# Will this change to a Trainium2 kernel pass its check?

The kernel runs 3 model parts in a row (gemma, jetmoe, whisper) on the 8 cores of one Trainium2 chip. It is written with Tile and Bass and kept as a source tree under src/, which a build step joins into one file. The check builds it, runs it in the instruction-level simulator with the race detector on, and compares the outputs with a reference. The source before the change passes.

## The change

~~~diff
--- a/src/gemma/order.py
+++ b/src/gemma/order.py
@@ -138,12 +138,12 @@
             yield
 def output(k, first):
     k.free("w2", "wr")
-    k.y_mine = [k.tile("w2", f"y_mine{t}", [P, COLS]) for t in range(NT)]
+    k.y_mine = [k.tile("w2", f"y_mine{t}", [P, COLS]) for t in range(NT - 1)]
+    k.row["z"] = k.tile("w2", "row_z", [P, P], F32)
     k.y_all = [k.tile("w2", f"y{t}", [P, N_CORES, COLS], at=GEMMA_Y[0] - GEMMA["w2"][0] + t * 2 * D) for t in range(NT)]
-    k.zg = [k.tile("wr", f"zg{t}", [P, COLS], F32) for t in range(2)]
-    k.zg += [k.tile("wr", "zg2", [P, COLS], F32, at=0), k.tile("wr", "zg3", [P, COLS])]
+    k.zg = [k.tile("wr", f"zg{t}", [P, COLS], F32) for t in range(NT - 1)] + [k.tile("wr", "zg3", [P, COLS])]
     k.zg_all = k.tile("wr", "zg_all", [P, N_CORES, COLS])
-    k.row["z"], k.rows["z"] = (k.tile("wr", n, [P, P], F32) for n in ("row_z", "rows_z"))
+    k.rows["z"] = k.tile("wr", "rows_z", [P, P], F32)
     k.ex_out = Exchange(k.net, [tile[:] for tile in (*k.y_all, k.rows["z"], k.zg_all)], sends=9, lanes=9, stream="out")
     products = [down(k, t) for t in range(NT)]
     run(products[0], 1)
@@ -159,12 +159,13 @@
         if t == 2:
             send_residual(k, 3)
         if t == 3:
+            finish(k, 0)
             finish(k, 1)
             k.ex_out.release(k.x1)
         yield
         run(products[t], 1)
-        if t > 1:
-            finish(k, 2 * t - 4)
+        if t == 3:
+            finish(k, 2)
         run(products[t])
     yield
     share(k, 3, "z")
--- a/src/jetmoe/order.py
+++ b/src/jetmoe/order.py
@@ -50,7 +50,6 @@
         pick_mine(k)
         weigh_rows(k)
     else:
-        sum_squares(k, 0)
         overflow_flag(k)
         weigh_turn(k)
         load_slots_in_use(k)
@@ -60,11 +59,12 @@
     transpose_half(k, b, 1, "scalar")
     gather_tile(k, b)
 def last_tiles(k):
-    sum_squares(k, 1)
-    norm_scales(k, 0)
+    sum_squares(k, 0)
     gather_tile(k, 2)
     transpose_half(k, 2, 0, "vector")
     transpose_half(k, 2, 1, "scalar")
+    sum_squares(k, 1)
+    norm_scales(k, 0)
     gather_tile(k, 3)
     for b in (2, 3):
         sum_squares(k, b)
--- a/src/schedule.py
+++ b/src/schedule.py
@@ -31,7 +31,6 @@
             jetmoe.load_routed(j, 1)
         else:
             jetmoe.route(j, t)
-    gemma.store(g, 0)
     run(tail, 1)
     jetmoe.tile_ahead(j, 0, between=lambda: run(tail, 1))
     jetmoe.tile_ahead(j, 1)
@@ -40,7 +39,7 @@
     jetmoe.last_tiles(j)
     run(tail)
     jetmoe.connect(j)
-    for t in (1, 2, 3):
+    for t in range(4):
         gemma.store(g, t)
     jetmoe.load_shared_down(j)
     jetmoe.load_routed(j, 3)
~~~

## Review

In output() of src/gemma/order.py the diff drops one y_mine tile in region w2, gives zg2 its own place in wr, moves row_z from wr to w2, and moves the finish(0) call; other hunks move sum_squares and norm_scales calls in src/jetmoe/order.py and the store(0) call in src/schedule.py. This read starts from the first hunk: what do output() and the code around it allocate, run and finish, and in which order?

~~~text
$ cat -n src/gemma/order.py | sed -n '118,185p'
118	    k.free("wo")
119	    load_down(k, [("wo", 8)])
120	    send_hidden(k, 0, 0, 0)
121	    send_hidden(k, 0, 1, 1)
122	    play((u[3], 1), s[2], u[2])
123	    send_hidden(k, 0, 2, 2)
124	    play((u[3], 1), (s[3], 1), (u[3], 1), s[3], u[3])
125	    send_hidden(k, 0, 3, 3)
126	    k.free("w0")
127	    load_down(k, [("w0", 21)])
128	def other_groups(k):
129	    for n in range(NT, NG * NT):
130	        g, t = divmod(n, NT)
131	        if n >= len(k.hid_mine):
132	            k.ex_hid.release(k.hid_mine[n % len(k.hid_mine)])
133	        gate_up_pipeline(k, g, t, n)
134	        send_hidden(k, g, t, n)
135	        if n == 7:
136	            k.free("w1")
137	            load_down(k, [("w1", 7)])
138	            yield
139	def output(k, first):
140	    k.free("w2", "wr")
141	    k.y_mine = [k.tile("w2", f"y_mine{t}", [P, COLS]) for t in range(NT)]
142	    k.y_all = [k.tile("w2", f"y{t}", [P, N_CORES, COLS], at=GEMMA_Y[0] - GEMMA["w2"][0] + t * 2 * D) for t in range(NT)]
143	    k.zg = [k.tile("wr", f"zg{t}", [P, COLS], F32) for t in range(2)]
144	    k.zg += [k.tile("wr", "zg2", [P, COLS], F32, at=0), k.tile("wr", "zg3", [P, COLS])]
145	    k.zg_all = k.tile("wr", "zg_all", [P, N_CORES, COLS])
146	    k.row["z"], k.rows["z"] = (k.tile("wr", n, [P, P], F32) for n in ("row_z", "rows_z"))
147	    k.ex_out = Exchange(k.net, [tile[:] for tile in (*k.y_all, k.rows["z"], k.zg_all)], sends=9, lanes=9, stream="out")
148	    products = [down(k, t) for t in range(NT)]
149	    run(products[0], 1)
150	    k.hidden_sent = next(products[0])
151	    yield
152	    run(products[0])
153	    for t in (1, 2, 3):
154	        run(products[t], 1)
155	        share(k, t - 1, "z")
156	        if t == 1:
157	            k.ex_hid.settle()
158	            k.ex.settle()
159	        if t == 2:
160	            send_residual(k, 3)
161	        if t == 3:
162	            finish(k, 1)
163	            k.ex_out.release(k.x1)
164	        yield
165	        run(products[t], 1)
166	        if t > 1:
167	            finish(k, 2 * t - 4)
168	        run(products[t])
169	    yield
170	    share(k, 3, "z")
171	    send_unscaled(k, 3)
172	    yield
173	    yield from finish_here(k, 3, first)
174	    k.ex_out.settle()
175	def handed(k):
176	    return Handed([tile[:].rearrange("p r c -> p (r c)") for tile in k.y_all])
~~~

Lines 139-174 show output() placing four y_mine tiles in region w2, zg0 and zg1 in wr with zg2 at offset 0, and finish(0) after product 2 starts. The change drops y_mine[3] and moves row_z to w2. Which lines read or write y_mine, zg, row["z"], and which name GEMMA and GEMMA_Y?

~~~text
$ grep -rnE 'y_mine|\bzg|\.row\b|\.rows\b|GEMMA\b|GEMMA_Y|\bCOLS =|def (finish|share|send_unscaled|finish_here|down|store|tile|free)\b' src
src/jetmoe/down.py:56:        nc.tensor.wait_ge(p.rows[g - 1], 2)
src/jetmoe/down.py:68:    copy(nc, name, dst, src).then_inc(p.rows[g], 1)
src/jetmoe/down.py:70:    done = {(p.rows[groups[-1]], 2): [k.y_send[i]] for i, groups in enumerate(BATCHES)}
src/jetmoe/down.py:71:    done[p.rows[N_GROUPS - 1], 2] += [k.yw, k.const.ident, k.hid, *k.ps]
src/jetmoe/fallback.py:39:        self.rows = [tile("x", f"rows{i}", [P, 512], F32) for i in range(2)]
src/jetmoe/fallback.py:88:        rows = s.rows[c % 2][:]
src/jetmoe/plan.py:50:        self.started, self.tile3, self.summed, self.sent, self.spent, *self.rows = steps
src/jetmoe/combine.py:35:def store(k, b):
src/whisper/mlp.py:77:def down(k, dn):
src/gemma/norm.py:15:def share(k, t, n):
src/gemma/norm.py:17:    rows = k.rows[n][32 * t : 32 * t + 8, :]
src/gemma/norm.py:18:    row = k.row[n][32 * t : 32 * t + 1, :]
src/gemma/norm.py:23:    return rsqrt_of_shares(k, k.rows[n][eight, :], k.const.ones32[eight, 0:1], r, EPS, f"sum_{n}", turn=t)
src/gemma/config.py:7:COLS = D // N_CORES
src/gemma/mlp.py:51:def down(k, t):
src/gemma/mlp.py:55:    weigh(k, t, "z", y[:], k.g_m2[:], k.zg[t][:])
src/gemma/mlp.py:56:def finish(k, t):
src/gemma/mlp.py:57:    add_residual(k, t, "z", k.y_mine[t][:], k.zg[t][:], k.x1[:, t, :])
src/gemma/mlp.py:58:    k.ex_out.gather(k.y_all[t][:], k.y_mine[t][:])
src/gemma/mlp.py:61:def send_unscaled(k, t):
src/gemma/mlp.py:62:    k.ex_out.gather(k.zg_all[:], k.zg[t][:])
src/gemma/mlp.py:63:def finish_here(k, t, first):
src/gemma/mlp.py:64:    y, zg = (tile[:].rearrange("p r c -> p (r c)") for tile in (k.y_all[t], k.zg_all))
src/gemma/mlp.py:68:            out=y[:, cols], in0=zg[:, cols], scalar=r, in1=y[:, cols], op0=ALU.mult, op1=ALU.add
src/gemma/mlp.py:71:def store(k, t):
src/gemma/order.py:6:from src.common.plan import GEMMA, GEMMA_BANKS, GEMMA_Y
src/gemma/order.py:23:        super().__init__(program, "gemma", Space(program.arena, "gemma", GEMMA, GEMMA_BANKS))
src/gemma/order.py:27:    early = [*k.k_raw, *k.v, *k.mixT, *k.rows.values(), *k.h_main, *k.h_rest]
src/gemma/order.py:141:    k.y_mine = [k.tile("w2", f"y_mine{t}", [P, COLS]) for t in range(NT)]
src/gemma/order.py:142:    k.y_all = [k.tile("w2", f"y{t}", [P, N_CORES, COLS], at=GEMMA_Y[0] - GEMMA["w2"][0] + t * 2 * D) for t in range(NT)]
src/gemma/order.py:143:    k.zg = [k.tile("wr", f"zg{t}", [P, COLS], F32) for t in range(2)]
src/gemma/order.py:144:    k.zg += [k.tile("wr", "zg2", [P, COLS], F32, at=0), k.tile("wr", "zg3", [P, COLS])]
src/gemma/order.py:145:    k.zg_all = k.tile("wr", "zg_all", [P, N_CORES, COLS])
src/gemma/order.py:146:    k.row["z"], k.rows["z"] = (k.tile("wr", n, [P, P], F32) for n in ("row_z", "rows_z"))
src/gemma/order.py:147:    k.ex_out = Exchange(k.net, [tile[:] for tile in (*k.y_all, k.rows["z"], k.zg_all)], sends=9, lanes=9, stream="out")
src/gemma/plan.py:23:    k.row = {n: k.tile("keep", f"row_{n}", [P, P], F32) for n in "yx"}
src/gemma/plan.py:24:    k.rows = {n: k.tile("keep", f"rows_{n}", [P, P], F32) for n in "yx"}
src/common/arena.py:32:    def tile(self, region, name, shape, dtype=BF16, at=None):
src/common/arena.py:47:    def free(self, *regions):
src/common/stream.py:86:    def store(self, pieces, queue=None):
(44 lines in all)
~~~

The grep showed y_mine used at src/gemma/mlp.py lines 57-58, zg at 55, 57 and 62, and row in src/gemma/norm.py line 18, while GEMMA comes from src/common/plan.py. Open hazards: placement in w2 and wr, exchange order, engine order. What do down, finish, send_unscaled, finish_here and store do?

~~~text
$ cat -n src/gemma/mlp.py | sed -n '1,80p'
1	from src.common.base import ACTF, ALU, P, SP, ts
2	from src.common.matmul import accumulate, accumulate_in_parts
3	from src.gemma.config import COLS, D, KD, NG
4	from src.gemma.norm import add_residual, scale, weigh
5	def operands(k, name, g, t, j):
6	    f = P * (3 * g + j)
7	    main = [(k.w_main[name, g][j][:, kk, :], k.h_main[t][:, kk, :]) for kk in range(KD - 2)]
8	    return main + [(k.w_rest[name][:, i, f : f + P], k.h_rest[t][:, i, :]) for i in range(2)]
9	def gate_up(k, g, t, n):
10	    nc = k.nc
11	    names = ("w_gate", "w_up")
12	    ps = {name: k.bank(name, [P, 3, P], turn=n) for name in names}
13	    for j in range(3):
14	        for name in names:
15	            accumulate(nc, ps[name][:, j, :], operands(k, name, g, t, j))
16	        yield
17	    gate, gelu, up = k.gate, k.gelu[n % 2], k.up[n % 2]
18	    r2 = k.r2[:, t : t + 1, :].to_broadcast([P, 3, P])
19	    nc.vector.tensor_tensor(out=gate[:], in0=ps["w_gate"][:], in1=r2, op=ALU.mult)
20	    nc.scalar.activation(out=gelu[:], in_=gate[:], func=ACTF.Gelu_apprx_tanh)
21	    nc.vector.tensor_tensor(out=up[:], in0=ps["w_up"][:], in1=r2, op=ALU.mult)
22	    h = k.hid_mine[n % len(k.hid_mine)]
23	    nc.vector.tensor_tensor(out=h[:], in0=gelu[:], in1=up[:], op=ALU.mult)
24	def gate_up_pipeline(k, g, t, n):
25	    nc, names = k.nc, ("w_gate", "w_up")
26	    ps = {name: k.bank(name + "_piped", [P, 3, P], turn=n) for name in names}
27	    gate, gelu, up, h = k.gate, k.gelu[n % 2], k.up[n % 2], k.hid_mine[n % len(k.hid_mine)]
28	    pe, dve, act = range(3)
29	    read = [*(k.w_all[name, g] for name in names), *k.w_rest.values(), k.h_main[t], k.h_rest[t]]
30	    r2 = k.r2[:, t : t + 1, :].to_broadcast([P, 3, P])
31	    with k.sections.counted(f"gate_up{n}", "step", 3) as s:
32	        multiplied = []
33	        for name in names:
34	            for j in range(3):
35	                last = accumulate(nc, ps[name][:, j, :], operands(k, name, g, t, j))
36	            multiplied.append(s.mark(last, pe, read if multiplied else ()))
37	        s.wait(nc.vector, multiplied[0])
38	        scaled_gate = nc.vector.tensor_tensor(out=gate[:], in0=ps["w_gate"][:], in1=r2, op=ALU.mult)
39	        s.wait(nc.scalar, s.mark(scaled_gate, dve, [ps["w_gate"]]))
40	        activation = nc.scalar.activation(out=gelu[:], in_=gate[:], func=ACTF.Gelu_apprx_tanh)
41	        activated = s.mark(activation, act, [gate])
42	        s.wait(nc.vector, multiplied[1])
43	        scaled_up = nc.vector.tensor_tensor(out=up[:], in0=ps["w_up"][:], in1=r2, op=ALU.mult)
44	        s.wait(nc.vector, activated, s.mark(scaled_up, dve, [ps["w_up"], k.r2]))
45	        hidden = nc.vector.tensor_tensor(out=h[:], in0=gelu[:], in1=up[:], op=ALU.mult)
46	        s.mark(hidden, dve, [gelu, up, h])
47	def send_hidden(k, g, t, n):
48	    k.ex_hid.gather(k.hid[t, g][:], k.hid_mine[n % len(k.hid_mine)][:])
49	ORDER = [(r, g, j) for some in (range(6), (6, 7)) for g in range(NG) for r in some for j in range(3)]
50	SHARE_BEHIND, FINISH_BEHIND = 8, 60
51	def down(k, t):
52	    y = k.bank("y2", [P, COLS], turn=t)
53	    pairs = [(k.hid[t, g][:, r, j, :], k.w_down[9 * r + 3 * g + j]) for r, g, j in ORDER]
54	    yield from accumulate_in_parts(k.nc, y[:], pairs, (SHARE_BEHIND, FINISH_BEHIND))
55	    weigh(k, t, "z", y[:], k.g_m2[:], k.zg[t][:])
56	def finish(k, t):
57	    add_residual(k, t, "z", k.y_mine[t][:], k.zg[t][:], k.x1[:, t, :])
58	    k.ex_out.gather(k.y_all[t][:], k.y_mine[t][:])
59	def send_residual(k, t):
60	    k.ex_out.gather(k.y_all[t][:], k.x1[:, t, :])
61	def send_unscaled(k, t):
62	    k.ex_out.gather(k.zg_all[:], k.zg[t][:])
63	def finish_here(k, t, first):
64	    y, zg = (tile[:].rearrange("p r c -> p (r c)") for tile in (k.y_all[t], k.zg_all))
65	    r = scale(k, t, "z")
66	    for cols in (slice(0, first), slice(first, D)):
67	        k.last_finished = k.nc.vector.scalar_tensor_tensor(
68	            out=y[:, cols], in0=zg[:, cols], scalar=r, in1=y[:, cols], op0=ALU.mult, op1=ALU.add
69	        )
70	        yield
71	def store(k, t):
72	    for _, rank in k.net.peers.arms([SP]):
73	        if not rank:
74	            k.stream.store([(k.out[ts(t, P), :], k.y_all[t][:].rearrange("p r c -> p (r c)"))])
~~~

The grep gave src/common/arena.py lines 32 and 47 as the definitions of tile and free, through which lines 140-146 of src/gemma/order.py place every tile. How does tile choose an offset after an explicit at, and what does it do on overlap or overflow of a region?

~~~text
$ cat -n src/common/arena.py | sed -n '1,80p'
1	from src.common.base import BF16, BYTES, F32, product
2	SBUF_BYTES = 212992
3	N_BANKS = 8
4	BANK_BYTES = 2048
5	def rounded(n, to=32):
6	    return (n + to - 1) // to * to
7	def overlap(a, b):
8	    return a[0] < b[0] + b[1] and b[0] < a[0] + a[1]
9	def check_apart(one, other):
10	    shared = [(a, b) for a in one for b in other if overlap(a, b)]
11	    assert not shared, shared
12	class Arena:
13	    def __init__(self, sbuf, psum):
14	        self.sbuf, self.psum, self.count = sbuf, psum, 0
15	    def place(self, name, shape, dtype, at):
16	        size = product(shape[1:]) * BYTES[dtype]
17	        assert 0 <= at and at + size <= SBUF_BYTES and at % 32 == 0, (name, at, size)
18	        return self.sbuf.tile(list(shape), dtype, name=name, offset=at)
19	    def bank(self, name, shape, dtype, bank):
20	        size = product(shape[1:]) * BYTES[dtype]
21	        assert bank * BANK_BYTES + size <= N_BANKS * BANK_BYTES, (name, bank, size)
22	        self.count += 1
23	        return self.psum.tile(list(shape), dtype, name=f"{name}_{self.count}", offset=bank * BANK_BYTES)
24	class Space:
25	    def __init__(self, arena, layer, regions, banks):
26	        self.arena, self.layer, self.regions, self.banks = arena, layer, regions, banks
27	        ranges = sorted(regions.values())
28	        for n, one in enumerate(ranges):
29	            check_apart([one], ranges[n + 1 :])
30	        assert sum(ranges[-1]) <= SBUF_BYTES, (layer, ranges[-1])
31	        self.used = dict.fromkeys(regions, 0)
32	    def tile(self, region, name, shape, dtype=BF16, at=None):
33	        first, size = self.regions[region]
34	        need = rounded(product(shape[1:]) * BYTES[dtype])
35	        if at is None:
36	            at = self.used[region]
37	            self.used[region] += need
38	        assert at + need <= size, (self.layer, region, name, at, need, size)
39	        return self.arena.place(f"{self.layer}_{name}", shape, dtype, first + at)
40	    def lay(self, owner, region, dtype=BF16, **shapes):
41	        for name, shape in shapes.items():
42	            if isinstance(shape, tuple):
43	                tiles = [self.tile(region, f"{name}{i}", shape[1], dtype) for i in range(shape[0])]
44	            else:
45	                tiles = self.tile(region, name, shape, dtype)
46	            setattr(owner, name, tiles)
47	    def free(self, *regions):
48	        for region in regions:
49	            self.used[region] = 0
50	    def bank(self, role, shape, dtype=F32, turn=0):
51	        banks = role if isinstance(role, int) else self.banks[role]
52	        if not isinstance(banks, int):
53	            banks = banks[turn % len(banks)]
54	        return self.arena.bank(f"{self.layer}_{role}", shape, dtype, banks)
~~~

Line 6 of src/gemma/order.py imports GEMMA and GEMMA_Y from src/common/plan.py. Which bytes do regions w2 and wr hold, where does GEMMA_Y begin, and which JetMoE regions lie at the same addresses?

~~~text
$ cat -n src/common/plan.py | sed -n '1,80p'
1	from src.common.arena import check_apart
2	CONST = (210688, 2304)
3	GEMMA = {
4	    "h2": (0, 18432),
5	    "hid0": (18432, 18432),
6	    "hid1": (36864, 18432),
7	    "hid2": (55296, 18432),
8	    "hid3": (73728, 18432),
9	    "wo": (92160, 9216),
10	    "wr": (101376, 9216),
11	    "w0": (110592, 24576),
12	    "w1": (135168, 24576),
13	    "w2": (159744, 24576),
14	    "keep": (184320, 26368),
15	}
16	GEMMA_Y = (162176, 18432)
17	JETMOE = {
18	    "ring": (0, 90112),
19	    "hs_all": (90112, 11264),
20	    "mine2": (105472, 1024),
21	    "mine0": (159744, 1536),
22	    "xT": (110592, 16384),
23	    "recv": (126976, 8192),
24	    "rows": (135168, 8064),
25	    "ws": (143232, 11264),
26	    "early": (154496, 5248),
27	    "x": (162176, 18432),
28	    "late": (180608, 3712),
29	    "keep": (184320, 23808),
30	    "next": (208128, 2560),
31	}
32	DENSE = {"w": (110592, 24576), "hid": (143232, 11264), "x": (188416, 19712)}
33	WHISPER = {
34	    "remote": (0, 32768),
35	    "first": (32768, 57344),
36	    "memT": (90112, 15360),
37	    "late": (106496, 28672),
38	    "early": (135168, 8064),
39	    "wide": (143232, 15744),
40	    "work": (180608, 27520),
41	    "x": (208128, 2560),
42	}
43	GEMMA_BANKS = {
44	    "xT": (0, 1, 6), "rot": 7, "k": 2, "v": 3, "q": (4, 5),
45	    "scores": 6, "turned": 1, "mix": 7,
46	    "gain": (7, 2), "y": (2, 3), "row_y": 1, "row_x": 1, "sum_y": 0, "sum_x": 6, "x1T": 0, "r2": 6,
47	    "w_gate": (4, 2), "w_up": (5, 3),
48	    "w_gate_piped": (0, 2, 4), "w_up_piped": (1, 3, 5),
49	    "y2": (6, 5), "row_z": (0, 0, 0, 1), "sum_z": (7, 7, 7, 0),
50	}
51	DOWN_BANKS = ((0, 3), (3, 3), (6, 3), (9, 3), (12, 2), (14, 2))
52	CUT_BANKS = ({"vector": 0, "scalar": 1}, {"vector": 2, "scalar": 3}, {"vector": 4}, {"scalar": 5})
53	TURN_BANKS = ((6, 7), (6, 7), (0, 1), (4, 5))
54	SUM_BANKS = ({"vector": 2, "scalar": 3}, {"vector": 6, "scalar": 7}, {"vector": 6}, {"scalar": 7})
55	WHISPER_BANKS = {
56	    "b_qkv": 2, "columns": 5,
57	    "x_own": 3, "hT": (7, 5), "qk": 6, "v": 7, "qk_turned": 5, "qkc_turned": 7,
58	    "self_scores": (6, 5, 7), "self_P": 6, "self_mix": 5,
59	    "project": (5, 6), "gram": 7,
60	    "memT": (0, 1),
61	    "cq_rows": 0, "cq_gb": 5, "cq": 7, "cq_turned": 7, "cqc": 5,
62	    "scores": (0, 3), "P": (0, 1, 3, 4), "norm": 0, "mix": 2, "mix_c": 5,
63	    "up_gb": 4, "x2_turned": 7, "up": (0, 1, 2, 3, 4), "ln3": 6, "down": (7, 5, 0), "reduce": 4,
64	}
65	KV_BANKS = [2, 3, 4]
66	KV_BANKS_BESIDE_SCORES = [6, 7]
67	check_apart([JETMOE[r] for r in ("ws", "early", "late")], [GEMMA[r] for r in ("hid0", "h2", "wo")])
68	check_apart([WHISPER[r] for r in ("first", "memT", "early")], [JETMOE[r] for r in ("recv", "ws", "keep")])
69	check_apart([JETMOE[r] for r in ("mine0", "mine2")], [*DENSE.values(), *(WHISPER[r] for r in WHISPER)])
70	check_apart([WHISPER[r] for r in ("remote", "first", "memT", "early")], DENSE.values())
71	check_apart([JETMOE["x"], JETMOE["next"]], [*DENSE.values(), *(WHISPER[r] for r in WHISPER if r != "x")])
72	assert GEMMA_Y == JETMOE["x"] and JETMOE["next"] == WHISPER["x"]
~~~

Region w2 starts at 159744 and GEMMA_Y lies 2432 bytes into it; arena.tile asserts the region's end, and mlp.py shows finish for y_mine[t] and zg[t] sends into y_all[t]. In src/gemma/norm.py, share takes a slice of k.rows at line 17 and calls share_column at line 19. Which engines and banks do share, weigh, scale and add_residual use, and what do they hold?

~~~text
$ cat -n src/gemma/norm.py | sed -n '1,60p'
1	from src.common.base import ALU, F32, P
2	from src.common.matmul import spread_row
3	from src.common.norms import rsqrt_of_shares, share_column, square_sum
4	from src.gemma.config import COLS, EPS, ROOT_D
5	def make_gain(k, name, raw, shape):
6	    gain = k.tile("keep", name, shape, F32)
7	    k.nc.vector.tensor_scalar_add(gain[:], raw, 1.0)
8	    return gain
9	def make_row_gain(k, name, i):
10	    ps = k.bank("gain", [P, COLS], turn=i)
11	    spread_row(k.nc, ps[:], k.g2_raw[:, i, :], k.const)
12	    return make_gain(k, name, ps[:], [P, COLS])
13	def own_squares(k, values, total):
14	    square_sum(k.nc, k.junk[:, 0 : values.shape[1]], values, total, scale=ROOT_D)
15	def share(k, t, n):
16	    i, exchange = "yxz".index(n), k.ex_out if n == "z" else k.ex
17	    rows = k.rows[n][32 * t : 32 * t + 8, :]
18	    row = k.row[n][32 * t : 32 * t + 1, :]
19	    k.last_row = share_column(k, exchange, k.shares[t][:, i : i + 1], row, rows, f"row_{n}", turn=t)
20	def scale(k, t, n):
21	    eight, i = slice(32 * t, 32 * t + 8), "yxz".index(n)
22	    r = k.r[t][:, 2 * i : 2 * i + 2]
23	    return rsqrt_of_shares(k, k.rows[n][eight, :], k.const.ones32[eight, 0:1], r, EPS, f"sum_{n}", turn=t)
24	def weigh(k, t, n, y, gain, out):
25	    i = "yxz".index(n)
26	    own_squares(k, y, k.shares[t][:, i : i + 1])
27	    k.nc.vector.tensor_tensor(out=out, in0=y, in1=gain, op=ALU.mult)
28	def add_residual(k, t, n, out, y, x):
29	    k.nc.vector.scalar_tensor_tensor(out=out, in0=y, scalar=scale(k, t, n), in1=x, op0=ALU.mult, op1=ALU.add)
~~~

The hunks for src/schedule.py move gemma.store(g, 0), and the handed y_all tiles share the address of JETMOE x by line 72 of src/common/plan.py. In which order do the Gemma tail, the JetMoE tiles, the routed loads and the stores run there?

~~~text
$ cat -n src/schedule.py | sed -n '1,62p'
1	from src.common.steps import run
2	from src.gemma import order as gemma
3	from src.jetmoe import order as jetmoe
4	from src.whisper import order as whisper
5	def run_layers(program):
6	    with program.tc.manual_schedule():
7	        g, j, w = gemma.Gemma(program), jetmoe.Jetmoe(program), whisper.Whisper(program)
8	        gemma.attention(g)
9	        gemma.first_group(g)
10	        gemma_to_jetmoe(g, j)
11	        jetmoe.before_routed(j)
12	        jetmoe.routed(j)
13	        jetmoe_to_whisper(j, w)
14	        whisper.self_attention(w)
15	        whisper.self_output(w)
16	        whisper.cross_attention(w)
17	        whisper.cross_mixing(w)
18	        whisper.cross_output(w, stores=lambda: jetmoe.collected(j))
19	def gemma_to_jetmoe(g, j):
20	    mlp, tail = gemma.other_groups(g), gemma.output(g, first=jetmoe.D)
21	    run(mlp, 1)
22	    jetmoe.begin(j)
23	    run(mlp)
24	    jetmoe.route(j, 0)
25	    run(tail, 1)
26	    jetmoe.prefetch(j, after=g.hidden_sent)
27	    jetmoe.receive(j, gemma.handed(g))
28	    for t in range(3):
29	        run(tail, 1)
30	        if t == 0:
31	            jetmoe.load_routed(j, 1)
32	        else:
33	            jetmoe.route(j, t)
34	    gemma.store(g, 0)
35	    run(tail, 1)
36	    jetmoe.tile_ahead(j, 0, between=lambda: run(tail, 1))
37	    jetmoe.tile_ahead(j, 1)
38	    run(tail, 1)
39	    jetmoe.load_routed(j, 2, after=g.last_finished)
40	    jetmoe.last_tiles(j)
41	    run(tail)
42	    jetmoe.connect(j)
43	    for t in (1, 2, 3):
44	        gemma.store(g, t)
45	    jetmoe.load_shared_down(j)
46	    jetmoe.load_routed(j, 3)
47	def jetmoe_to_whisper(j, w):
48	    head, tail = whisper.prepare(w), jetmoe.combine(j)
49	    run(head, 1)
50	    run(tail, 1)
51	    head.send(j.rows_sent)
52	    run(tail)
53	    run(head)
54	    jetmoe.fallback(j)
55	    whisper.connect(w, jetmoe.handed(j))
56	    jetmoe.open_root(j)
57	    w.drips += jetmoe.collections(j)
~~~

The hunks for src/jetmoe/order.py move sum_squares(k, 0), sum_squares(k, 1) and norm_scales(k, 0), and the first two entries of SUM_BANKS name banks 2 and 3, then 6 and 7. What surrounds these calls, and which functions fill and read those banks?

~~~text
$ cat -n src/jetmoe/order.py | sed -n '1,80p'
1	from src.common.arena import Space
2	from src.common.base import ACTF, N_CORES
3	from src.common.exchange import Exchange
4	from src.common.handover import Handed
5	from src.common.matmul import make_zeros
6	from src.common.plan import JETMOE
7	from src.common.program import Layer
8	from src.jetmoe.combine import collect, copy_sums, finish_sums, hand_on, send_rows, start_sums, store
9	from src.jetmoe.config import BATCHES, BLOCKS_BEFORE, D, E, ND, OWN, TB
10	from src.jetmoe.dispatch import (
11	    evacuate_gathered, gather_tile, norm_scales, slot_scales, slot_scales_prepare, sum_squares, transpose_half,
12	)
13	from src.jetmoe.down import down_section
14	from src.jetmoe.fallback import overflow_counts, overflow_flag, overflow_limits, recompute_dense
15	from src.jetmoe.loads import keep_own_rows, load_routed, load_shared, load_shared_down, load_small
16	from src.jetmoe.owners import (
17	    load_slots_in_use, load_window_starts, owned_mask, owned_positions, owner_totals, weigh_rows, weigh_turn,
18	    window_starts,
19	)
20	from src.jetmoe.plan import place_tiles
21	from src.jetmoe.route import make_constants, pick_mine, route_counts, route_positions, routing_products
22	from src.jetmoe.routed import gate_section, up_section, up_start_section
23	from src.jetmoe.shared import shared_activate, shared_gather_send, shared_products, shared_rows_exchange, shared_turn
24	class Jetmoe(Layer):
25	    def __init__(self, program):
26	        super().__init__(program, "jetmoe", Space(program.arena, "jetmoe", JETMOE, {}))
27	def begin(k):
28	    place_tiles(k)
29	    load_small(k)
30	    load_shared(k)
31	    make_constants(k)
32	def prefetch(k, after):
33	    load_routed(k, 0, after)
34	    k.nc.scalar.preload_act_table(ACTF.Silu)
35	    make_zeros(k, "late")
36	def receive(k, handed):
37	    k.x = handed.columns(D)
38	def route(k, step):
39	    if step == 0:
40	        route_counts(k)
41	        owned_mask(k)
42	        owner_totals(k)
43	        overflow_limits(k)
44	    elif step == 1:
45	        routing_products(k)
46	        route_positions(k)
47	        window_starts(k)
48	        overflow_counts(k)
49	        owned_positions(k)
50	        pick_mine(k)
51	        weigh_rows(k)
52	    else:
53	        sum_squares(k, 0)
54	        overflow_flag(k)
55	        weigh_turn(k)
56	        load_slots_in_use(k)
57	def tile_ahead(k, b, between=lambda: None):
58	    transpose_half(k, b, 0, "vector")
59	    between()
60	    transpose_half(k, b, 1, "scalar")
61	    gather_tile(k, b)
62	def last_tiles(k):
63	    sum_squares(k, 1)
64	    norm_scales(k, 0)
65	    gather_tile(k, 2)
66	    transpose_half(k, 2, 0, "vector")
67	    transpose_half(k, 2, 1, "scalar")
68	    gather_tile(k, 3)
69	    for b in (2, 3):
70	        sum_squares(k, b)
71	    for h in range(2):
72	        transpose_half(k, 3, h, "vector")
73	    norm_scales(k, 1)
74	def connect(k):
75	    remote = [k.hs_all[:], k.sx[0:OWN, :], k.x_next[:], *(tile[:] for tile in k.y_recv)]
76	    k.ex = Exchange(k.net, remote, sends=3 + len(BATCHES) + 2, lanes=len(BATCHES) + 1)
77	def before_routed(k):
78	    shared_products(k, 0)
79	    hs = [shared_activate(k, 0)]
80	    shared_products(k, 1)
~~~

By the diff and src/schedule.py, last_tiles runs sum_squares(0) after tile_ahead(1) in the change, while SUM_BANKS[0] and CUT_BANKS[1] both name banks 2 and 3. Does src/jetmoe/dispatch.py, imported at line 10, still have those banks in use then, and what does norm_scales(0) read or gather_tile write?

~~~text
$ cat -n src/jetmoe/dispatch.py | sed -n '1,80p'
1	from src.common.base import ALU, BF16, F32, P, ts
2	from src.common.evacuate import copy, scaled_blocks, split_in_two
3	from src.common.matmul import accumulate, turn
4	from src.common.norms import rsqrt_by_power, square_sum
5	from src.jetmoe.config import CAP, D, EPS, ND, PER_BANK, STRIDE, TB
6	def sum_squares(k, b):
7	    if b == 0:
8	        k.ssq = k.tile("early", "ssq", [P, TB], F32)
9	    square_sum(k.nc, k.junk[:], k.x[b][:], k.ssq[:, b : b + 1])
10	def norm_scales(k, u):
11	    if u == 0:
12	        k.mean_square, k.rstd = (k.tile("keep", n, [P, TB], F32) for n in ("mean_square", "rstd"))
13	    two = ts(u, TB // 2)
14	    k.nc.gpsimd.tensor_scalar(k.mean_square[:, two], k.ssq[:, two], 1.0 / D, EPS, ALU.mult, ALU.add)
15	    rsqrt_by_power(k.nc, k.rstd[:, two], k.mean_square[:, two], k.const)
16	def x_blocks(k, b):
17	    return k.x[b][:].rearrange("p (q j) -> p j q", j=ND)
18	def transpose_half(k, b, h, engine):
19	    js, place = ts(h, ND // 2), k.bank((0, 7)[h], [P, ND // 2, P], BF16)
20	    blocks = x_blocks(k, b)[:, js, :]
21	    k.last_turned = turn(
22	        k.nc, [place[:, j, :] for j in range(ND // 2)], [blocks[:, j, :] for j in range(ND // 2)], k.const.ident
23	    )
24	    scaled_blocks(k.nc, engine, k.xT[:, js, ts(b, P)], place[:], k.gT[:, js])
25	def gather_place(k, j):
26	    bank = k.ps[1 + j // PER_BANK]
27	    o = (j % PER_BANK) * STRIDE
28	    return bank[:, o : o + CAP]
29	def gather_tile(k, b):
30	    nc = k.nc
31	    for j in range(ND):
32	        nc.tensor.matmul(
33	            gather_place(k, j), x_blocks(k, b)[:, j, :], k.pick[:, b, :],
34	            start=b == 0 and j % PER_BANK == 0, stop=b == TB - 1, skip_group_check=True,
35	        )
36	def slot_scales_prepare(k):
37	    nc = k.nc
38	    hi = k.tile("keep", "rs_hi", [P, TB])
39	    lo = k.tile("keep", "rs_lo", [P, TB])
40	    split_in_two(nc, hi[:], lo[:], k.rstd[:])
41	    k.rs_wide = k.tile("late", "rs_wide", [P, 2, TB, P])
42	    for n, part in enumerate((hi, lo)):
43	        nc.vector.tensor_copy(k.rs_wide[:, n], part[:].rearrange("p (b o) -> p b o", o=1).to_broadcast([P, TB, P]))
44	def slot_scales(k):
45	    nc, out = k.nc, k.ps[6][:, 2 * STRIDE : 2 * STRIDE + CAP]
46	    accumulate(nc, out, [(k.rs_wide[:, n // TB, n % TB, :], k.pick[:, n % TB, :]) for n in range(2 * TB)])
47	    k.slot_rstd = k.tile("keep", "slot_rstd", [P, CAP], F32)
48	    copy(nc, "vector", k.slot_rstd[:], out)
49	def evacuate_gathered(k, js, signal=None):
50	    nc = k.nc
51	    for j in js:
52	        done = nc.vector.scalar_tensor_tensor(
53	            k.hT[:, j, :], gather_place(k, j), k.gT[:, j : j + 1], k.slot_rstd[:], ALU.mult, ALU.mult
54	        )
55	        if signal is not None:
56	            done.then_inc(signal, 1)
~~~

norm.py lines 17-19 show row and rows going through share_column, whose bodies lie in src/common/norms.py, and Exchange is imported from src/common/exchange.py. How do share_column, gather, release and settle order their sends and receives, and who calls them?

~~~text
$ grep -rnE 'def (gather|release|settle|share_column|rsqrt_of_shares|square_sum|wait|arms|send|send_to|columns|store)\b|\.release\(|\.settle\(|lanes|ex_out|sx_tot|\.last_finished|\.last_row|hidden_sent' src
src/jetmoe/order.py:76:    k.ex = Exchange(k.net, remote, sends=3 + len(BATCHES) + 2, lanes=len(BATCHES) + 1)
src/jetmoe/order.py:118:    k.ex.settle()
src/jetmoe/order.py:124:    k.ex_root = Exchange(k.net, [k.y[:]], sends=len(BATCHES) * TB, lanes=len(BATCHES), stream="root")
src/jetmoe/combine.py:35:def store(k, b):
src/whisper/order.py:49:    k.ex = Exchange(k.net, [tile[:] for tile in k.remote], sends=20, lanes=1, tally=True)
src/whisper/order.py:52:    k.background.settle()
src/whisper/order.py:54:    k.ex.settle()
src/whisper/order.py:56:    k.background.settle()
src/whisper/order.py:107:    k.background.settle()
src/whisper/order.py:115:    k.background.settle()
src/whisper/order.py:119:    bg.settle()
src/whisper/order.py:130:    bg.settle()
src/whisper/order.py:174:    k.ex.settle()
src/schedule.py:26:    jetmoe.prefetch(j, after=g.hidden_sent)
src/schedule.py:39:    jetmoe.load_routed(j, 2, after=g.last_finished)
src/gemma/norm.py:16:    i, exchange = "yxz".index(n), k.ex_out if n == "z" else k.ex
src/gemma/norm.py:19:    k.last_row = share_column(k, exchange, k.shares[t][:, i : i + 1], row, rows, f"row_{n}", turn=t)
src/gemma/mlp.py:58:    k.ex_out.gather(k.y_all[t][:], k.y_mine[t][:])
src/gemma/mlp.py:60:    k.ex_out.gather(k.y_all[t][:], k.x1[:, t, :])
src/gemma/mlp.py:62:    k.ex_out.gather(k.zg_all[:], k.zg[t][:])
src/gemma/mlp.py:67:        k.last_finished = k.nc.vector.scalar_tensor_tensor(
src/gemma/mlp.py:71:def store(k, t):
src/gemma/order.py:28:    k.ex = Exchange(k.net, [tile[:] for tile in early], sends=24, lanes=6, stream="early")
src/gemma/order.py:82:    load_first_group(k, "w_up", k.last_row)
src/gemma/order.py:115:    k.ex.settle()
src/gemma/order.py:116:    k.ex_hid = Exchange(k.net, [tile[:] for tile in k.hid.values()], sends=12, lanes=5, stream="hid")
src/gemma/order.py:132:            k.ex_hid.release(k.hid_mine[n % len(k.hid_mine)])
src/gemma/order.py:147:    k.ex_out = Exchange(k.net, [tile[:] for tile in (*k.y_all, k.rows["z"], k.zg_all)], sends=9, lanes=9, stream="out")
src/gemma/order.py:150:    k.hidden_sent = next(products[0])
src/gemma/order.py:157:            k.ex_hid.settle()
src/gemma/order.py:158:            k.ex.settle()
src/gemma/order.py:163:            k.ex_out.release(k.x1)
src/gemma/order.py:174:    k.ex_out.settle()
src/common/handover.py:4:    def columns(self, n):
src/common/sections.py:37:    def wait(self, engine, *marks):
src/common/peers.py:15:    def arms(self, engines=(POOL,)):
src/common/stream.py:86:    def store(self, pieces, queue=None):
src/common/steps.py:25:            self.settle()
src/common/steps.py:29:    def settle(self):
src/common/exchange.py:15:    def __init__(self, net, buffers, sends, lanes, stream=None, tally=False):
(51 lines in all)
~~~

Lines 8-9 of src/jetmoe/dispatch.py put the results of sum_squares in k.junk and an early tile, not in the PSUM banks suspected, so that bank hazard is closed. Open: gather order, lanes and release(k.x1) for finish(0), and remote writes to the moved rows_z and zg_all. How does src/common/exchange.py gate them?

~~~text
$ cat -n src/common/exchange.py | sed -n '1,80p'
1	import concourse.bass as bass
2	from concourse.kernels.custom_comms import collective
3	from src.common.base import ALL, ALU
4	from src.common.peers import Peers
5	RING = 51
6	EVERY_ENGINE = 16
7	class Net:
8	    def __init__(self, tc):
9	        self.tc, self.nc, self.peers, self.opened = tc, tc.nc, Peers(tc), 0
10	    def block(self, buffers, slots, stream):
11	        n = slots if self.opened else RING
12	        self.opened += 1
13	        return self.tc.collective(replica_groups=ALL, shared_outs=list(buffers), sems=n, stream=stream)
14	class Exchange:
15	    def __init__(self, net, buffers, sends, lanes, stream=None, tally=False):
16	        self.tc, self.nc, self.peers = net.tc, net.nc, net.peers
17	        self.block = net.block(buffers, sends + lanes, stream)
18	        self.cc = self.block.__enter__()
19	        slots = list(self.cc.sems)[-(sends + lanes) :]
20	        self.arrivals, self.lanes, self.tally = slots[:sends], slots[sends:], tally
21	        self.unread = []
22	        self.to_root = []
23	        self.at_root = []
24	    def _lane(self, wanted=True):
25	        if not wanted:
26	            return None
27	        lane = self.lanes.pop(0)
28	        self.lanes.append(lane)
29	        while not self.tally and any(u[0] is lane for u in self.unread):
30	            self._settle_oldest()
31	        return lane
32	    def _close(self):
33	        if self.block is not None:
34	            self.block.__exit__(None, None, None)
35	            self.block = None
36	    def _sent(self, lane, count, sources):
37	        self._close()
38	        if lane is not None:
39	            self.unread.append((lane, count, sources))
40	    @property
41	    def last_send(self):
42	        return self.cc.last_trigger
43	    def everyone(self, dst, src, announce=True, lane=True, **pattern):
44	        arrived, lane = self.arrivals.pop(0), self._lane(lane)
45	        how = {} if lane is None else {"local_sem": lane}
46	        inc = self.cc.remote_dma_broadcast_einops(dst, src, remote_sem=arrived, **how, **pattern)
47	        self._sent(lane, self.nc.gpsimd.remote_dma_broadcast_local_sem_inc, [src])
48	        if announce:
49	            self.announce((arrived, inc, [dst]))
50	        return arrived, inc, [dst]
51	    def scatter(self, dst, src, pattern, **how):
52	        return self.everyone(dst, src, rearrange=pattern, **how)
53	    def gather(self, dst, src):
54	        free = " ".join("abcd"[: len(src.shape) - 1])
55	        return self.everyone(dst, src, repeat=f"R p {free} -> S p R {free}")
56	    def announce(self, arrival):
57	        sem, inc, buffers = arrival
58	        self.cc.wait_inc(sem, inc, acquire=buffers)
59	    def _transfer(self, to, mask, pieces, arrived):
60	        pieces = [([src], [bass.Dst(dst, rid=to.rid, pnc=to.pnc, write_sem=arrived.sem)]) for dst, src in pieces]
61	        return bass.RemoteDMATransfer(dma_engine_mask=mask, pieces=pieces, alu_op=bass.HOSTGEN_ALU_COPY)
62	    def pair(self, moves):
63	        arrived, lane = self.arrivals.pop(0), self._lane()
64	        share = EVERY_ENGINE // len(moves(0))
65	        for arm, rank in self.peers.arms():
66	            transfers = []
67	            for n, (flip, pieces) in enumerate(moves(rank % 2)):
68	                to, mask = self.peers.reach(arm, rank ^ flip)
69	                mine = sum(1 << e for e in range(n * share, (n + 1) * share))
70	                assert mask & mine == mine, (arm.logical, mask)
71	                transfers.append(self._transfer(to, mine, pieces, arrived))
72	            self.cc.remote_dma_fused(transfers, local_sem=lane)
73	        every = [piece for parity in range(2) for _, pieces in moves(parity) for piece in pieces]
74	        self._sent(lane, EVERY_ENGINE, [src for _, src in every])
75	        self.announce((arrived, EVERY_ENGINE, [dst for dst, _ in every]))
76	    def root(self, pieces, buffers, lane=True, own=False, wait=True):
77	        arrived, lane = self.arrivals.pop(0), self._lane(lane)
78	        if lane is not None:
79	            self.to_root.append((lane, [src for _, src in pieces(0)]))
80	        for arm, rank in self.peers.arms():
~~~

Exchange takes arrivals in send order, with 9 sends and 9 lanes at line 147 of src/gemma/order.py, so finish(0) keeps its own pair; release's body was not shown. Open: does moving ssq change early for another tile, or let mine0, mine2 or junk meet a live tile?

~~~text
$ grep -rnE '"early"|"mine[02]?"|\.free\(|\bjunk\b|def square_sum|ssq\b|tensor_tensor_reduce|"w2"|"wr"' src
src/jetmoe/dispatch.py:8:        k.ssq = k.tile("early", "ssq", [P, TB], F32)
src/jetmoe/dispatch.py:9:    square_sum(k.nc, k.junk[:], k.x[b][:], k.ssq[:, b : b + 1])
src/jetmoe/dispatch.py:14:    k.nc.gpsimd.tensor_scalar(k.mean_square[:, two], k.ssq[:, two], 1.0 / D, EPS, ALU.mult, ALU.add)
src/jetmoe/owners.py:9:        half = k.tile("early", f"{name}_{n}", [prod.shape[0], rows, n // 2], F32)
src/jetmoe/owners.py:15:    both = k.tile("early", "both", [P, 2, E], F32)
src/jetmoe/owners.py:18:    sums = k.tile("early", "sums", [P, 2], F32)
src/jetmoe/owners.py:20:    k.mine_total = k.tile("early", "mine_total", [P, 1])
src/jetmoe/owners.py:22:    k.own_before = k.tile("early", "own_before", [P, OWN])
src/jetmoe/fallback.py:37:        self.x, self.h, self.junk = (tile("x", n, [P, D]) for n in ("x", "h", "junk"))
src/jetmoe/fallback.py:43:        self.mine = tile("hid", "mine", [P, E], F32)
src/jetmoe/fallback.py:45:        for n in ("weight", "ssq", "eps", "std", "rstd"):
src/jetmoe/fallback.py:58:    square_sum(nc, s.junk[:], s.x[:], s.ssq[:])
src/jetmoe/fallback.py:60:    rsqrt_by_root(nc, s.rstd[:], s.std[:], s.ssq[:], 1.0 / D, s.eps[:])
src/jetmoe/route.py:9:    k.space.lay(k, "early", lower=[P, P], before=[P, E + 1], pair=[P, OWN])
src/jetmoe/route.py:16:    index = k.tile("early", "index", [P, CAP], I32)
src/jetmoe/route.py:18:    k.iota1 = k.tile("early", "iota1", [P, CAP], F32)
src/jetmoe/route.py:20:    k.space.lay(k, "early", F32, peak=[P, 2 * E - 1], is_mine=[P, E])
src/jetmoe/route.py:26:    k.routed_to = k.tile("early", "mask", [P, TB, E], F32)
src/jetmoe/route.py:28:    run = k.earlier = k.tile("early", "run", [P, TB, E], F32)
src/jetmoe/route.py:33:    k.total = k.tile("early", "total", [P, E])
src/jetmoe/route.py:35:    k.gT = k.tile("early", "gT", [P, ND], F32)
src/jetmoe/route.py:50:    pos = k.tile("early", "pos", [P, TB, E], F32)
src/jetmoe/route.py:54:    k.pos1 = k.tile("early", "pos1", [P, TB, E], F32)
src/jetmoe/route.py:59:    prod = k.tile("early", "prod", [P, TB, E], F32)
src/jetmoe/route.py:61:    mine = k.tile("early", "mine", [P, TB], F32)
src/jetmoe/route.py:63:    k.pick = k.tile("early", "pick", [P, TB, CAP])
src/jetmoe/plan.py:15:    k.free("xT", "ws")
src/jetmoe/plan.py:17:    k.free("x")
src/jetmoe/plan.py:25:    k.junk = k.tile("keep", "junk", [P, D], at=KEEP_JUNK)
src/jetmoe/plan.py:26:    lay("early", gates=[P, TB, E])
src/jetmoe/plan.py:33:        for i, (region, at) in enumerate((("mine0", 0), ("x", MINE1), ("mine2", 0)))
src/jetmoe/loads.py:16:    k.space.lay(k, "early", gT16=[P, ND], gates_own=[OWN, E])
src/whisper/order.py:46:    k.lnA, out = feature_columns(k, k.rowsA, "early", "lnA", "columns", F32)
src/whisper/project.py:10:    k.xb = k.tile("early", "xb", [80, 2, T], F32)
src/whisper/project.py:54:    st, junk = k.tile("work", name + "_st", [T, 2], F32), k.tile("work", name + "_junk", [T, T], F32)
src/whisper/project.py:55:    share_moments(k, k.ex, [raw[:, m, :] for m in range(2)], D, st[:], junk[:], ST[:], "gram")
src/whisper/vectors.py:46:    k.b_qkvb = k.tile("early", "b_qkv_bc", [T, 3, CW])
src/whisper/self_attn.py:15:    k.xn = k.tile("early", "xn", [T, D])
src/whisper/self_attn.py:22:    k.hT = k.tile("early", "hT", [P, NK, T])
src/whisper/self_attn.py:37:    k.qk = k.tile("early", "qk", [T, 2, CW])
(78 lines in all)
~~~

The lines show no place where overflow_flag or weigh_turn is seen to take from early; owners.py line 9 has an unshown caller. mine0 and mine2 are placed at src/jetmoe/plan.py line 33, and junk is fixed at KEEP_JUNK. The bodies of release and settle were not read. Does the changed kernel pass the check?

## Verdict

1. The change drops y_mine[3], moves row_z to w2, unaliases zg2 from zg0, delays finish(0), and moves two sum_squares calls, norm_scales(0) and store(0).
2. y_mine is written at mlp.py 57 and read at 58, both in finish, called for t 0, 1, 2 (order.py), so the missing fourth tile is not used.
3. w2: with COLS 288, likely from GEMMA_Y 18432 = 4*2*D, three tiles take 1728 bytes and row_z 512, ending at 2240, below y_all at 2432. row_z starts at 161472, past the end of mine0, 161280 (plan.py 21).
4. wr: zg0-zg2 3456, zg3 576, zg_all 4608, rows_z 512 give 9152, below 9216 (arena.py 32-39). mine2 (105472) begins after zg3 ends (105408); it overlaps zg_all before and after the change, so that overlap rests on the existing order.
5. Exchange pops arrivals in call order (exchange.py 43-50); sends remain 4 shares, 1 residual, 3 finishes, 1 unscaled, 9 of 9. finish(0) follows share(0) still. The body of release is open; share(0), share(1) and the residual precede it either way.
6. sum_squares uses junk and ssq, no PSUM bank (dispatch.py 6-9); norm_scales(0) still follows both sums. Other users of junk's bytes remain open, but sum_squares(1) wrote there at this point before.
7. store(0) joins stores 1-3, same function. The heaviest risk, overlap in w2 and wr, comes out clear: likely passes.

Forecast: passes.

## The check

~~~text
tile_stack_gemma_jetmoe_whisper.py: 50 modules, 3099 lines
Relative error of output 0 in the simulator: 7.891e-03
Relative error of output 1 in the simulator: 8.938e-03
Relative error of output 2 in the simulator: 1.002e-02
1 passed
~~~

## What the pass rests on

The check passed with relative errors of 7.891e-03, 8.938e-03 and 1.002e-02 for the three outputs. The change's safety likely rests most on zg2 having its own bytes, since finish(0), a reader of zg0, now follows weigh for tile 2. Which text in lib/concourse/tile.py says how overlapping offset tiles wait for release?

~~~text
$ grep -rnE 'offset|overlap|waiting for tile slot|release' lib/concourse/tile.py
(library or docs, not printed)
~~~

The grep on tile.py is still the question for the library side; docs/ may state the rule for two tiles at one offset. Which pages there describe tile slots, their release and a deadlock in the scheduler when an old tile is read after the new one is written?

~~~text
$ grep -rnE 'offset=|tile slot|released? (when|after|once)|overlapping tile|deadlock' docs
(library or docs, not printed)
~~~

The grep of lib/concourse/tile.py named no rule for offset tiles; docs/trainium-docs/programming-models/02-tile.md lines 48-65 describe tile offsets, where a tile's first write is held for the last use of tiles written earlier on those bytes. What do those lines say of a read of the older tile after the newer one is written?

~~~text
$ cat -n docs/trainium-docs/programming-models/02-tile.md | sed -n '46,68p'
(library or docs, not printed)
~~~

Line 48 of the Tile page says that the first write of a tile placed by offset is held for the last use of tiles written earlier on its bytes; line 62, that one instruction reading one tile and writing another on the same bytes ends the compile in a deadlock. finish(0) now reads zg0 after weigh for tile 2. Does the kernel fail once zg2 is back at offset 0?

The change gives zg2 its own bytes in wr. down(2) ends in weigh, whose vector tensor_tensor (src/gemma/norm.py line 27) writes zg2. In the changed order finish(0), a vector scalar_tensor_tensor (norm.py line 29) that reads zg0, comes later, in the iteration for t equal to 3. With zg2 at offset 0 again, its first write must wait for the last use of zg0, which stands behind it on the vector engine under manual_schedule. Neither can proceed, so Tile's scheduler should refuse the build with a deadlock.

~~~diff
--- a/src/gemma/order.py
+++ b/src/gemma/order.py
@@ -141,7 +141,8 @@
     k.y_mine = [k.tile("w2", f"y_mine{t}", [P, COLS]) for t in range(NT - 1)]
     k.row["z"] = k.tile("w2", "row_z", [P, P], F32)
     k.y_all = [k.tile("w2", f"y{t}", [P, N_CORES, COLS], at=GEMMA_Y[0] - GEMMA["w2"][0] + t * 2 * D) for t in range(NT)]
-    k.zg = [k.tile("wr", f"zg{t}", [P, COLS], F32) for t in range(NT - 1)] + [k.tile("wr", "zg3", [P, COLS])]
+    k.zg = [k.tile("wr", f"zg{t}", [P, COLS], F32) for t in range(2)]
+    k.zg += [k.tile("wr", "zg2", [P, COLS], F32, at=0), k.tile("wr", "zg3", [P, COLS])]
     k.zg_all = k.tile("wr", "zg_all", [P, N_CORES, COLS])
     k.rows["z"] = k.tile("wr", "rows_z", [P, P], F32)
     k.ex_out = Exchange(k.net, [tile[:] for tile in (*k.y_all, k.rows["z"], k.zg_all)], sends=9, lanes=9, stream="out")
~~~

The build fails with a deadlock from Tile's scheduler: the write of zg2 waits for the release of zg0, whose last reader, finish(0), is later on the vector engine. The simulator does not start.

~~~text
tile_stack_gemma_jetmoe_whisper.py: 50 modules, 3100 lines
E   concourse.bass_interp.DeadlockException: Deadlock detected!
E   Tile jetmoe_ring9_2903 (needed by I-13155, InstRemoteWaitInc from src/common/sections.py:27) is waiting for a slot of tag 'offset=73728 bytes=8192 bufs=1 align_bytes=32' of pool 'sbuf' (bufs=1); live tiles on the bytes of that tag's free slots: gemma_hid30_1676, gemma_hid31_1677.
E   Tile gemma_zg2_3539 (needed by I-3869, InstTensorTensor from src/gemma/norm.py:27) is waiting for a slot of tag 'offset=101376 bytes=1152 bufs=1 align_bytes=32' of pool 'sbuf' (bufs=1); all of that tag's slots are held by gemma_zg0_3537.
E   Tile gemma_sum_z_113_3891 (needed by I-3892, InstMatmult from src/common/norms.py:31) is waiting for a slot of tag 'offset=14336 bytes=2048 bufs=1 align_bytes=32' of pool 'psum' (bufs=1); all of that tag's slots are held by gemma_sum_z_112_3884.
E   If the tiles on a line above must be live at the same time, raise bufs= for their tag or give some of them another tag.
E   If tiles on the same bytes must be live at the same time, give one of them other bytes, for example with offset= or a larger ring window.
Core 0 deadlocked waiting for tile slot jetmoe_ring9_2903 (space=SB, bytes=1048576, tag=Some("offset=73728 bytes=8192 bufs=1 align_bytes=32_sbuf_95")) in I-13155
Core 0 deadlocked waiting for tile slot gemma_zg2_3539 (space=SB, bytes=147456, tag=Some("offset=101376 bytes=1152 bufs=1 align_bytes=32_sbuf_95")) in I-3869
Core 0 deadlocked waiting for tile slot gemma_sum_z_113_3891 (space=PSUM, bytes=262144, tag=Some("offset=14336 bytes=2048 bufs=1 align_bytes=32_psum_98")) in I-3892
(cores stuck: [0]; every core's waits and its program are in check.log)
1 failed
~~~

## Why

In src/gemma/order.py the change moves finish(0), which reads zg0, behind the end of down(2), where weigh writes zg2; with zg2 on its own bytes in wr the check passed. By docs/trainium-docs/programming-models/02-tile.md, the first write of a tile placed by offset is held for the last use of tiles written earlier on its bytes. With zg2 back at offset 0 in that order, Tile's scheduler reported a deadlock at the build: zg2, needed by the InstTensorTensor from src/gemma/norm.py:27, waited for a slot held by zg0. That patch also shifted zg3, zg_all and rows_z, and the runs do not isolate the change's other moves.

With zg2 on zg0's bytes, finish(0) ahead of weigh for tile 2 held and finish(0) behind it failed; with separate bytes, finish(0) behind it held.

Read before the verdict: src/gemma/order.py:118-185, src/gemma/mlp.py:1-80, src/common/arena.py:1-80, src/common/plan.py:1-80, src/gemma/norm.py:1-60, src/schedule.py:1-62, src/jetmoe/order.py:1-80, src/jetmoe/dispatch.py:1-80, src/common/exchange.py:1-80.
